# Will this change to a Trainium2 kernel pass its check?

The kernel runs 4 model parts in a row (lintf, samvit, mingru, tinystar) on the 8 cores of one Trainium2 chip. It is written with Tile and Bass and kept as a source tree under src/, which a build step joins into one file. The check builds it, runs it in the instruction-level simulator with the race detector on, and compares the outputs with a reference. The source before the change passes.

## The change

~~~diff
--- a/src/mingru/gates.py
+++ b/src/mingru/gates.py
@@ -13,8 +13,8 @@
     th, feed, side, keep, shut, trail, zs = (k.t["min_" + n] for n in ("th", "feed", "side", "keep", "shut", "trail", "zs"))
     (f, mf), (u, mu), (y, my) = project(k, s)
     m = s.act.activation(th[:], f, ACT.Tanh, bias=k.t["min_halfb"][:], scale=0.5, after=[mf], last=[k.banks[plan.F]])
-    ms = s.pool.tensor_scalar(shut[:], th[:], -0.5, 0.5, OP.mult, OP.add, after=[m])
-    mk = s.dve.tensor_scalar(keep[:], th[:], 0.5, 0.5, OP.mult, OP.add, after=[m])
+    ms = s.dve.tensor_scalar(shut[:], th[:], -0.5, 0.5, OP.mult, OP.add, after=[m])
+    mk = s.dve.tensor_scalar(keep[:], th[:], 0.5, 0.5, OP.mult, OP.add)
     my = s.act.activation(side[:], y, ACT.Silu, after=[my], last=[k.banks[plan.Y]])
     mu = s.dve.scalar_tensor_tensor(feed[:], u, vectors.column(k, "mingru_b_u"), shut[:], OP.add, OP.mult, after=[mu, ms], last=[k.banks[plan.U]])
     m = s.dve.tensor_tensor_scan(trail[:], keep[:], feed[:], 0.0, OP.mult, OP.add, after=[mk, mu])
--- a/src/schedule.py
+++ b/src/schedule.py
@@ -39,9 +39,10 @@
         groups[16:16] = [tin_loads.past(ins, "k"), tin_loads.past(ins, "v")]
         take = Stream(k, groups, ORDER).take
         pid = setup.first(k, take)
-        take(3)
+        take(1)
         sam_bias.load(k, k.sp, pid)
         vectors.load(k, "samvit", k.sp)
+        take(1)
         setup.zeros(k)
         lintf(k, take)
         samvit(k, take)
@@ -51,7 +52,7 @@
     with section(k, "lin_in") as s:
         state.run(k, s, norm_in.run(k, s, norm_in.stats(k, s)))
     exchange.all_gather(k, "state", k.t["lin_parts"][:], k.t["lin_part"][:].rearrange(FLAT), "R p c -> S p R c")
-    take(6, "sent lin_part")
+    take(7, "sent lin_part")
     vectors.load(k, "mingru", k.sp)
     vectors.load(k, "tinystar", k.sp)
     with section(k, "lin_q") as s:
@@ -115,6 +116,8 @@
     exchange.all_gather(k, "normed", k.t["min_h"][:], k.t["min_sh"][:].rearrange(FLAT), "R p c -> S p R c")
     exchange.all_gather(k, "x", k.t["min_x"][:], k.t["sam_y"][:, 0:4, :].rearrange(FLAT), "R p c -> S p R c")
     take(1, "min_h")
+    with section(k, "tin_pair_keys") as s:
+        tin_keys.pair_keys(k, s)
     with section(k, "sam_rows") as s:
         rows.to_rows(k, s, k.t["sam_y"], k.t["sam_rows"][:], sam_plan.ROWS)
         s.holds(k.t["sam_y"], k.t["sam_rows"], k.t["ident"])
@@ -134,10 +137,10 @@
     with section(k, "tin_turn") as s:
         tin_keys.turn(k, s, range(6))
     outputs.store(k, "y1")
+    with section(k, "tin_pair_values") as s:
+        tin_keys.pair_values(k, s)
     with section(k, "min_attend") as s:
         min_second.attend(k, s)
-    with section(k, "tin_values") as s:
-        tin_keys.pair_values(k, s)
     with section(k, "min_mlp") as s:
         min_second.mlp(k, s)
     tables.use(k, "ln_exp")
--- a/src/tinystar/keys.py
+++ b/src/tinystar/keys.py
@@ -14,28 +14,33 @@
     for name in ("q", "kn", "vn"):
         s.pool.memset(k.t["tin_" + name][:], 0.0)
     s.holds(m, *(k.t["tin_" + n] for n in ("q", "kn", "vn")))
+def pair_up(k, s, name, slot):
+    main = k.w[name].rearrange("p (c a) (j e) -> p c a j e", a=2, e=64)
+    dst = slot[:, 0:3840].rearrange("p (c j a e) -> p c j a e", c=PAIRS, j=MAIN, a=2)
+    for a in range(2):
+        s.pool.tensor_copy(dst[:, :, :, a, :], main[:, :, a])
+    k.w[name + "2"], k.w[name + "2_tail"] = dst, slot[:, 3840:4608].rearrange("p (c e) -> p c e", c=PAIRS)
+    s.holds(slot, k.slot_of[name])
+    return k.w[name + "2_tail"]
+def pair_keys(k, s):
+    tail = pair_up(k, s, "tin_k", k.slot_of["lin_wo"])
+    for a in (0, 64):
+        s.pool.tensor_copy(tail[:, :, a : a + 64], k.w["tin_k_tail"])
 def turn(k, s, pairs):
-    main, tail, kt, tt = k.w["tin_k"].rearrange("p b (j e) -> p b j e", e=64), k.w["tin_k_tail"], k.t["tin_kt"], k.t["tin_tt"]
+    main, tail, kt, tt = k.w["tin_k2"], k.w["tin_k2_tail"], k.t["tin_kt"], k.t["tin_tt"]
     free = {}
     for c in pairs:
         b = plan.TURN[c % 2]
         ps = bank(k, b, [P, 6, P], BF)
-        tiles = [(ps[a * 64 : a * 64 + 64, j, :], main[:, 2 * c + a, j, :]) for a in range(2) for j in range(MAIN)]
-        tiles += [(ps[a * 64 : a * 64 + 64, MAIN, :], tail[:, c, :]) for a in range(2)]
+        tiles = [(ps[:, j, :], main[:, c, j].rearrange("p a e -> p (a e)")) for j in range(MAIN)] + [(ps[:, MAIN, :], tail[:, c, :])]
         m = mm.transposes(s.pe, tiles, k.t["ident"][:], after=free.get(b, ()))
         copy = (s.dve.tensor_copy, s.act.copy)[c % 2]
         copy(kt[:, c], ps[:, 0:MAIN], after=[m])
         free[b] = [copy(tt[:, c], ps[:, MAIN])]
-    s.holds(kt, tt, k.t["ident"], k.slot_of["tin_k"], *(k.banks[b] for b in plan.TURN))
+    s.holds(kt, tt, k.t["ident"], k.slot_of["lin_wo"], *(k.banks[b] for b in plan.TURN))
 def pair_values(k, s):
-    main, tail, slot = k.w["tin_v"].rearrange("p (c a) (j e) -> p c a j e", a=2, e=64), k.w["tin_v_tail"], k.slot_of["tin_k"]
-    v2 = slot[:, 0:3840].rearrange("p (c j a e) -> p c j a e", c=PAIRS, j=MAIN, a=2)
-    v2_tail = slot[:, 3840:4608].rearrange("p (c e) -> p c e", c=PAIRS)
-    z = s.pool.memset(v2_tail, 0.0)
-    for a in range(2):
-        s.dve.tensor_copy(v2[:, :, :, a, :], main[:, :, a])
+    tail = pair_up(k, s, "tin_v", k.slot_of["tin_k"])
+    s.pool.memset(tail, 0.0)
     for a in (0, 64):
-        s.act.copy(v2_tail[a : a + 64, :, a : a + 64], tail[a : a + 64], after=[z])
-    k.w["tin_v2"], k.w["tin_v2_tail"] = v2, v2_tail
-    s.holds(slot, k.slot_of["tin_v"])
+        s.pool.tensor_copy(tail[a : a + 64, :, a : a + 64], k.w["tin_v_tail"][a : a + 64])
 
~~~

## Review

Nothing has been printed yet beyond the change itself, which touches gates.py, schedule.py and tinystar/keys.py. In what order does src/schedule.py run the sections and stream takes?

~~~text
$ cat -n src/schedule.py | sed -n '1,80p'
1	from contextlib import ExitStack
2	from src import outputs, setup
3	from src.common import arena, consts, exchange, mm, rows, tables, vectors
4	from src.common.kit import Kit
5	from src.common.section import section
6	from src.common.stream import Stream
7	from src.lintf import loads as lin_loads
8	from src.lintf import mix, norm_in, query, state
9	from src.lintf import plan as lin_plan
10	from src.lintf import second as lin_second
11	from src.mingru import gates, own, stats
12	from src.mingru import loads as min_loads
13	from src.mingru import plan as min_plan
14	from src.mingru import second as min_second
15	from src.samvit import attention as sam_attention
16	from src.samvit import bias as sam_bias
17	from src.samvit import loads as sam_loads
18	from src.samvit import plan as sam_plan
19	from src.samvit import project_in
20	from src.samvit import second as sam_second
21	from src.tinystar import attention as tin_attention
22	from src.tinystar import keys as tin_keys
23	from src.tinystar import loads as tin_loads
24	from src.tinystar import plan as tin_plan
25	from src.tinystar import queries
26	from src.tinystar import second as tin_second
27	SLOTS = 16
28	FLAT = "p a b -> p (a b)"
29	ORDER = [*range(16), 0, 6, 7, 8, 9, 10, 11, 12, 13, 1, 2]
30	PLANS = (consts.PLAN, vectors.PLAN, lin_plan.TENSORS, sam_plan.TENSORS, min_plan.TENSORS, tin_plan.TENSORS)
31	def run(tc, ins, outs):
32	    with ExitStack() as es:
33	        k = Kit(tc, ins, outs)
34	        es.enter_context(arena.placed(k, PLANS, SLOTS))
35	        k.gathers = outputs.gathers(k)
36	        es.enter_context(exchange.opened(k, k.gathers))
37	        es.enter_context(tc.manual_schedule())
38	        groups = [*lin_loads.loads(ins), *sam_loads.loads(ins), *min_loads.loads(ins), *tin_loads.loads(ins)]
39	        groups[16:16] = [tin_loads.past(ins, "k"), tin_loads.past(ins, "v")]
40	        take = Stream(k, groups, ORDER).take
41	        pid = setup.first(k, take)
42	        take(3)
43	        sam_bias.load(k, k.sp, pid)
44	        vectors.load(k, "samvit", k.sp)
45	        setup.zeros(k)
46	        lintf(k, take)
47	        samvit(k, take)
48	        mingru(k, take)
49	        tinystar(k, take)
50	def lintf(k, take):
51	    with section(k, "lin_in") as s:
52	        state.run(k, s, norm_in.run(k, s, norm_in.stats(k, s)))
53	    exchange.all_gather(k, "state", k.t["lin_parts"][:], k.t["lin_part"][:].rearrange(FLAT), "R p c -> S p R c")
54	    take(6, "sent lin_part")
55	    vectors.load(k, "mingru", k.sp)
56	    vectors.load(k, "tinystar", k.sp)
57	    with section(k, "lin_q") as s:
58	        query.run(k, s)
59	    with section(k, "cols_lintf") as s:
60	        vectors.columns(k, s, "lintf", 2)
61	    with section(k, "lin_attend1") as s:
62	        x2 = lin_second.output(k, s, 1, mix.mixed(k, s, 1, mix.state(k, s)))
63	        ready = lin_second.normed(k, s, 1, *x2)
64	        tables.use(k, "gelu")
65	        lin_second.down(k, s, 1, x2[0], lin_second.up(k, s, 1, ready))
66	    tables.use(k, "ln_exp")
67	    with section(k, "cols_samvit") as s:
68	        vectors.columns(k, s, "samvit", 3)
69	def lintf_first_half(k, part):
70	    if part == 0:
71	        with section(k, "lin_mixed0") as s:
72	            mix.mixed(k, s, 0)
73	    if part == 1:
74	        with section(k, "lin_norm0") as s:
75	            lin_second.normed(k, s, 0, *lin_second.output(k, s, 0, None))
76	    if part == 2:
77	        with section(k, "lin_up0") as s:
78	            lin_second.up(k, s, 0)
79	    if part == 3:
80	        with section(k, "lin_down0") as s:
~~~

What runs in the second half of src/schedule.py, where the changed pair sections are placed?

~~~text
$ cat -n src/schedule.py | sed -n '81,160p'
81	            rows.to_rows(k, s, k.t["lin_y0"], k.t["lin_rows0"][:], lin_plan.REST[0]["rows"], [lin_second.down(k, s, 0)])
82	            s.holds(k.t["lin_rows0"])
83	def samvit(k, take):
84	    with section(k, "sam_kv") as s:
85	        project_in.keys_values(k, s)
86	    exchange.pair_swap(k, "kv", [(k.t["sam_k"][:, 1], k.t["sam_k"][:, 0]), (k.t["sam_v"][64:128, :], k.t["sam_v"][0:64, :])])
87	    take(4)
88	    with section(k, "sam_q") as s:
89	        project_in.queries(k, s)
90	        rows.to_rows(k, s, k.t["lin_y1"], k.t["lin_rows1"][:], lin_plan.REST[1]["rows"])
91	        s.holds(k.t["lin_rows1"], k.t["lin_y1"])
92	    outputs.send(k, "y0", 1)
93	    lintf_first_half(k, 0)
94	    with section(k, "sam_attention") as s:
95	        sam_second.attend(k, s, sam_attention.run(k, s))
96	    exchange.pair_swap(k, "hidden_in", [(k.t["sam_hh"][:, 1], k.t["sam_hh"][:, 0])])
97	    take(6)
98	    lintf_first_half(k, 1)
99	    with section(k, "idle") as s:
100	        mm.idle(k, s, 7, sam_plan.UP[0])
101	    tables.use(k, "gelu")
102	    with section(k, "sam_mlp") as s:
103	        sam_second.mlp(k, s)
104	    exchange.pair_swap(k, "sums", [(k.t["sam_recv"][:], k.t["sam_send"][:])])
105	    lintf_first_half(k, 2)
106	    tables.use(k, "ln_exp")
107	    with section(k, "min_cols") as s:
108	        vectors.columns(k, s, "mingru", 0)
109	    with section(k, "min_gain") as s:
110	        stats.fold_gain(k, s)
111	def mingru(k, take):
112	    with section(k, "sam_finish") as s:
113	        stats.normed(k, s, sam_second.finish(k, s, 4))
114	    tables.use(k, "silu")
115	    exchange.all_gather(k, "normed", k.t["min_h"][:], k.t["min_sh"][:].rearrange(FLAT), "R p c -> S p R c")
116	    exchange.all_gather(k, "x", k.t["min_x"][:], k.t["sam_y"][:, 0:4, :].rearrange(FLAT), "R p c -> S p R c")
117	    take(1, "min_h")
118	    with section(k, "sam_rows") as s:
119	        rows.to_rows(k, s, k.t["sam_y"], k.t["sam_rows"][:], sam_plan.ROWS)
120	        s.holds(k.t["sam_y"], k.t["sam_rows"], k.t["ident"])
121	    with section(k, "tin_cols") as s:
122	        vectors.columns(k, s, "tinystar", 1)
123	    lintf_first_half(k, 3)
124	    with section(k, "min_gates") as s:
125	        gates.run(k, s)
126	    tables.use(k, "ln_exp")
127	    exchange.all_to_all(k, "z", k.t["min_z"][:], k.t["min_zs"][:].rearrange(FLAT), "R p (S c) -> S p R c")
128	    take(6, "sent min_zs")
129	    with section(k, "min_own") as s:
130	        own.run(k, s)
131	    outputs.send(k, "y1")
132	    outputs.send(k, "y0", 0)
133	    outputs.store(k, "y0")
134	    with section(k, "tin_turn") as s:
135	        tin_keys.turn(k, s, range(6))
136	    outputs.store(k, "y1")
137	    with section(k, "min_attend") as s:
138	        min_second.attend(k, s)
139	    with section(k, "tin_values") as s:
140	        tin_keys.pair_values(k, s)
141	    with section(k, "min_mlp") as s:
142	        min_second.mlp(k, s)
143	    tables.use(k, "ln_exp")
144	def tinystar(k, take):
145	    with section(k, "tin_attention") as s:
146	        ready = queries.normed(k, s)
147	        q = queries.spread_heads(k, s, ready)
148	        mk, mv = queries.new_key_value(k, s)
149	        p = tin_attention.probabilities(k, s, tin_attention.maxima(k, s, q, mk))
150	        tin_second.attend(k, s, tin_attention.values(k, s, p, mv))
151	    tables.use(k, "gelu")
152	    exchange.all_gather(k, "step", k.t["tin_hh"][:], k.t["tin_hn"][:].rearrange(FLAT), "R p c -> S p R c")
153	    with section(k, "min_rows") as s:
154	        rows.to_rows(k, s, k.t["min_y"], k.t["min_rows"][:], min_plan.ROWS)
155	        s.holds(k.t["min_y"], k.t["min_rows"], k.t["ident"])
156	    outputs.send(k, "y2")
157	    with section(k, "tin_mlp") as s:
158	        tin_second.mlp(k, s)
159	    exchange.all_to_all(k, "step_sums", k.t["tin_parts"][:], k.t["tin_part"][:].rearrange(FLAT), "R p (S c) -> S p R c")
160	    outputs.store(k, "y2")
~~~

The schedule imports Stream from src/common/stream.py. How does the stream assign groups to slots, and what does a take wait for?

~~~text
$ cat -n src/common/stream.py | sed -n '1,45p'
1	from math import prod
2	from src.common.arena import SLOT
3	from src.common.kit import P
4	RUN = 512
5	SEMS = 8
6	PATTERNS = {1: ("p (a) -> p a",), 2: ("p (a b) -> p a b",), 3: ("p (a b c) -> p a b c",)}
7	def whole(src, *shape):
8	    return [(lambda v: v, src)], shape
9	def strips(src, *shape):
10	    n = shape[-1]
11	    return [(lambda v, c=c: v[:, :, c : min(c + RUN, n)], src[:, :, c : min(c + RUN, n)]) for c in range(0, n, RUN)], shape
12	def cols(w, lo=0, hi=None):
13	    hi = w.shape[1] if hi is None else hi
14	    return strips(w[:, lo:hi].rearrange("(k p) n -> p k n", p=P), w.shape[0] // P, hi - lo)
15	def rows(w, lo, hi):
16	    return strips(w[lo * P : hi * P, :].rearrange("(k p) n -> p k n", p=P), hi - lo, w.shape[1])
17	def side_by_side(*ws):
18	    kk, n = ws[0].shape
19	    pieces = [(lambda v, i=i: v[:, :, i, :], w[:, :].rearrange("(k p) n -> p k n", p=P)) for i, w in enumerate(ws)]
20	    return pieces, (kk // P, len(ws), n)
21	class Stream:
22	    def __init__(self, k, groups, order):
23	        self.k, self.groups, self.order, self.next = k, list(groups), order, 0
24	        self.sems = [k.tc.alloc_semaphore(f"load{i}") for i in range(SEMS)]
25	    def load(self, queue, behind=()):
26	        k, i, group, sem = self.k, self.order[self.next], self.groups[self.next], self.sems[self.next % SEMS]
27	        slot, at, n, done = k.slots[i], 0, 0, {}
28	        with k.tc.tile_critical(name=f"load{self.next}", done=done):
29	            for name in behind:
30	                nop = queue.clobber_nop if name.startswith("sent ") else queue.keepalive_nop
31	                nop([queue.lower_ap(k.t[name.removeprefix("sent ")][:])])
32	            for name, (pieces, shape) in group:
33	                size = prod(shape)
34	                view = slot[:, at : at + size].rearrange(*PATTERNS[len(shape)], **dict(zip("abc", shape)))
35	                for select, src in pieces:
36	                    queue.dma_start(out=select(view), in_=src).then_inc(sem, 16)
37	                    n += 16
38	                k.w[name], k.slot_of[name] = view, slot
39	                at += size
40	            assert at <= SLOT, group
41	            done[(sem, n)] = [slot[:], *(k.t[name.removeprefix("sent ")][:] for name in behind)]
42	        self.next += 1
43	    def take(self, n, *behind, queue=None):
44	        for i in range(n):
45	            self.load(queue or self.k.sp, () if i else behind)
~~~

The stream code showed loads cycling over 8 semaphores and ORDER naming slots. The change moves the write of shut from pool to dve in gates.py and drops one after mark. Next, src/common/section.py: what do section, holds, after and last do with waits and releases?

~~~text
$ cat -n src/common/section.py | sed -n '1,40p'
1	from contextlib import contextmanager
2	NAMES = ("pe", "act", "dve", "pool")
3	class Lane:
4	    def __init__(self, name, engine, sem, done):
5	        self.engine, self.sem, self.done, self.n, self.passed = engine, sem, done, 0, {}
6	        self.serial = name == "pool"
7	    def wait(self, *marks):
8	        for lane, n in filter(None, marks):
9	            if self.passed.get(id(lane), 0) < n:
10	                self.engine.wait_ge(lane.sem, n)
11	                self.passed[id(lane)] = n
12	    def count(self, inst, last=()):
13	        inst.then_inc(self.sem, 1)
14	        self.n += 1
15	        if last:
16	            self.done.setdefault((self.sem, self.n), []).extend(t[:] for t in last)
17	        return self, self.n
18	    def __getattr__(self, name):
19	        call = getattr(self.engine, name)
20	        def counted(*args, after=(), last=(), **kw):
21	            self.wait(*after, (self, self.n) if self.serial else None)
22	            return self.count(call(*args, **kw), last)
23	        return counted
24	class Section:
25	    def __init__(self, k):
26	        self.done, self.held = {}, []
27	        self.lanes = [Lane(n, getattr(k, n), k.sems[n], self.done) for n in NAMES]
28	        self.pe, self.act, self.dve, self.pool = self.lanes
29	    def holds(self, *tensors):
30	        self.held += [t[:] for t in tensors]
31	    def close(self):
32	        for lane in self.lanes:
33	            if lane.n:
34	                self.done.setdefault((lane.sem, lane.n), []).extend(self.held)
35	@contextmanager
36	def section(k, name):
37	    s = Section(k)
38	    with k.tc.tile_critical(name=name, done=s.done):
39	        yield s
40	        s.close()
~~~

The section code showed that pool operations are serial in Section, that its call wrapper has the engine of the calling lane wait for the marks given in after, and that holds and last feed the done map. The change makes pair_up fill the lin_wo slot from tin_k. The schedule showed groups built from four loads modules with past k and v inserted at index 16. Which groups, with which weight names, does src/lintf/loads.py list?

~~~text
$ grep -rnE '\(\"[a-z]+_[a-z0-9_]+\"|return|def |for |\]' src/lintf/loads.py
2:def loads(ins):
3:    yield [("lin_wk", cols(ins["lintf_w_k"])), ("lin_wv", cols(ins["lintf_w_v"]))]
4:    yield [("lin_wq", cols(ins["lintf_w_q"])), ("lin_wo", cols(ins["lintf_w_o"]))]
5:    for i in range(2):
6:        yield [(f"lin_up{i}", cols(ins["lintf_w_mup"], i * 1024, i * 1024 + 1024))]
7:    for i in range(2):
8:        yield [(f"lin_down{i}", rows(ins["lintf_w_mdown"], i * 8, i * 8 + 8))]
~~~

schedule.py 39 puts tin_k and tin_v at indices 16 and 17, for which ORDER names slots 0 and 6. Next, src/tinystar/loads.py: what shapes do past and the later groups have?

~~~text
$ cat -n src/tinystar/loads.py | sed -n '1,13p'
1	from src.common.stream import cols, rows, side_by_side, whole
2	def cache(past):
3	    main = whole(past[:, 0, 0:640, :].rearrange("b (p j) e -> p b (j e)", j=5), 12, 320)
4	    tail = past[:, 0, 640:704, :].rearrange("(c a) p e -> a p c e", a=2)
5	    return main, ([(lambda v, a=a: v[a * 64 : a * 64 + 64], tail[a]) for a in range(2)], (6, 64))
6	def past(ins, c):
7	    main, tail = cache(ins[f"tinystar_{c}_past"])
8	    return [(f"tin_{c}", main), (f"tin_{c}_tail", tail)]
9	def loads(ins):
10	    yield [("tin_wq", cols(ins["tinystar_w_q"]))]
11	    yield [("tin_wkk", side_by_side(ins["tinystar_w_k"], ins["tinystar_w_k"])), ("tin_wv", cols(ins["tinystar_w_v"]))]
12	    yield [("tin_wo", cols(ins["tinystar_w_o"]))]
13	    yield [("tin_up0", cols(ins["tinystar_w_up"])), ("tin_down0", rows(ins["tinystar_w_down"], 0, 3))]
~~~

The lintf lines give six groups with lin_wq and lin_wo as group 1, so in slot 1 by ORDER, and ORDER lists slot 1 again at index 25. Open hazards: slot 1 being reloaded between the pair section and turn, the th wait in gates.py, pool order and semaphore counts. How many groups does src/samvit/loads.py yield?

~~~text
$ cat -n src/samvit/loads.py | sed -n '1,9p'
1	from src.common.stream import cols, rows
2	def loads(ins):
3	    for w in "kvq":
4	        yield [("sam_w" + w, cols(ins["samvit_w_" + w]))]
5	    yield [("sam_wo", cols(ins["samvit_w_o"]))]
6	    for i in range(2):
7	        yield [(f"sam_up{i}", cols(ins["samvit_w_up"], i * 768, i * 768 + 768))]
8	    for i in range(2):
9	        yield [(f"sam_down{i}", rows(ins["samvit_w_down"], i * 6, i * 6 + 6))]
~~~

Six lintf groups, two past groups and four tinystar groups have been read. How many groups does src/mingru/loads.py yield, which fixes the index at which tin_wo is loaded?

~~~text
$ cat -n src/mingru/loads.py | sed -n '1,9p'
1	from src.common.stream import cols, rows, side_by_side
2	def loads(ins):
3	    yield [("min_w3", side_by_side(*(ins["mingru_w_" + c] for c in "yuf")))]
4	    yield [("min_wo", rows(ins["mingru_w_o"], 0, 8))]
5	    for i in range(3):
6	        at = i * 512, i * 512 + 512
7	        yield [(f"min_gate{i}", cols(ins["mingru_w_mgate"], *at)), (f"min_up{i}", cols(ins["mingru_w_mup"], *at))]
8	    yield [("min_down0", rows(ins["mingru_w_mdown"], 0, 8))]
9	    yield [("min_down1", rows(ins["mingru_w_mdown"], 8, 12))]
~~~

Counts now: 6 lintf, 8 samvit, 2 past, 7 mingru and 4 tinystar groups make 27, so tin_wo is group 25 and goes to slot 1, the slot that pair_keys fills. Does any take, Stream or slots line beyond schedule.py alter this order?

~~~text
$ grep -rnE 'take\(|k\.slots|ORDER|Stream\(' src
src/schedule.py:29:ORDER = [*range(16), 0, 6, 7, 8, 9, 10, 11, 12, 13, 1, 2]
src/schedule.py:40:        take = Stream(k, groups, ORDER).take
src/schedule.py:42:        take(3)
src/schedule.py:54:    take(6, "sent lin_part")
src/schedule.py:87:    take(4)
src/schedule.py:97:    take(6)
src/schedule.py:117:    take(1, "min_h")
src/schedule.py:128:    take(6, "sent min_zs")
src/common/arena.py:38:        k.slots = [nc.alloc_sbuf_tensor_at(f"slot{i}", [P, SLOT], BF, offset=base + i * SLOT * 2) for i in range(slots)]
src/common/stream.py:27:        slot, at, n, done = k.slots[i], 0, 0, {}
src/common/stream.py:43:    def take(self, n, *behind, queue=None):
src/setup.py:13:    take(1, queue=k.act)
~~~

The take list is complete: changed counts 1, 1, 1, 7, 4, 6, 1, 6 put index 25 in the last take, ahead of tin_turn. The stream and section both open tile_critical with a done map. Which docs lines describe manual_schedule and done, and hence whether turn waits for the newest write of slot 1?

~~~text
$ grep -rnE 'manual_schedule|done=|tile_critical' docs
(library or docs, not printed)
~~~

The keys turned from slot 1 end in tin_kt and tin_tt. Next, src/tinystar/attention.py: how do the scores read tin_kt and tin_tt, and do they reach the output?

~~~text
$ cat -n src/tinystar/attention.py | sed -n '1,69p'
1	from src.common import mm, norm
2	from src.common.arena import bank
3	from src.common.kit import ACT, BF, OP, P, X
4	from src.tinystar import plan
5	from src.tinystar.config import KT, MAIN, N, PAIRS
6	TILES = (3, 3, 1)
7	def scores(k, s, g, after, less=None):
8	    kt, tt, q, kn, mask = (k.t["tin_" + n] for n in ("kt", "tt", "q", "kn", "masks"))
9	    out = bank(k, plan.S[g], [P, TILES[g], 144])
10	    qc = lambda c: q[:, c].rearrange("p a h -> p (a h)")
11	    mms = []
12	    if less is not None:
13	        for i in range(2):
14	            row = less[:, i, :].unsqueeze(1).broadcast_to([72, TILES[g], 72])
15	            mms.append((out[:, :, i * 72 : i * 72 + 72], k.t["ones"][0:72, :], row))
16	    for j in range(3 * g, min(3 * g + 3, MAIN)):
17	        mms += [(out[:, j % 3, c * 24 : c * 24 + 24], kt[:, c, j, :], qc(c)) for c in range(PAIRS)]
18	    if g == 1:
19	        mms += [(out[:, 2, c * 24 : c * 24 + 24], tt[:, c, :], qc(c)) for c in range(PAIRS)] + [(out[:, 2, :], k.t["ident"][:], mask[:, 0, :])]
20	    if g == 2:
21	        mms += [(out[:, 0, :], kn[:], q[:].rearrange("p c a h -> p (c a h)")), (out[:, 0, :], k.t["ident"][:], mask[:, 1, :])]
22	    return out, mm.chain(s.pe, mms, after=after)
23	def maxima(k, s, queries, new_key):
24	    m1, m2, m3, mx, d = (k.t["tin_" + n] for n in ("m1", "m2", "m3", "m", "d"))
25	    out, m = scores(k, s, 0, queries)
26	    a = s.dve.tensor_reduce(m1[:], out.rearrange("p j c -> p c j"), X, OP.max, after=[m])
27	    out, m = scores(k, s, 1, ())
28	    b = s.dve.tensor_reduce(m2[:], out.rearrange("p j c -> p c j"), X, OP.max, after=[m])
29	    out, m = scores(k, s, 2, [new_key])
30	    m = s.dve.tensor_tensor(m1[:], m1[:], m2[:], OP.max, after=[a, b, m])
31	    m = s.dve.tensor_tensor(m3[:], m1[:], out[:, 0, :], OP.max, after=[m])
32	    tp = bank(k, plan.MAX, [72, 2, P], BF)
33	    m = mm.transposes(s.pe, ((tp[:, i, :], m3[:, i * 72 : i * 72 + 72]) for i in range(2)), k.t["ident"][:], after=[m])
34	    m = s.dve.tensor_reduce(mx[:], tp, X, OP.max, negate=True, after=[m])
35	    diagonal = k.t["ident"][0:72, 0:72].unsqueeze(1).broadcast_to([72, 2, 72])
36	    m = s.dve.tensor_tensor(d[:], diagonal, mx[:].unsqueeze(2).broadcast_to([72, 2, 72]), OP.mult, after=[m])
37	    s.holds(m1, m2, m3, mx, d, k.banks[plan.MAX])
38	    return m
39	def probabilities(k, s, less):
40	    p, marks = k.t["tin_p"], []
41	    for g, n in enumerate(TILES):
42	        out, m = scores(k, s, g, [less], k.t["tin_d"])
43	        m = s.act.activation(p[:, 3 * g : 3 * g + n, :], out, ACT.Exp, after=[m])
44	        marks += [m] * n
45	    s.holds(p, *(k.t["tin_" + n] for n in ("kt", "tt", "q", "kn", "masks")), *(k.banks[b] for b in plan.S))
46	    return marks
47	def values(k, s, ready, new_value):
48	    p, vn, rinv, mix, tmp = (k.t["tin_" + n] for n in ("p", "vn", "rinv", "mix", "tmp"))
49	    main, tail = k.w["tin_v2"], k.w["tin_v2_tail"]
50	    den, out = bank(k, plan.DEN, [P, 144]), bank(k, plan.MIX, [P, 144])
51	    cols = lambda c: slice(c * 24, c * 24 + 24)
52	    mms = [(out[:, cols(c)], main[:, c, j].rearrange("p a e -> p (a e)"), p[:, j, cols(c)], [ready[j]]) for j in range(MAIN) for c in range(PAIRS)]
53	    mms += [(out[:, cols(c)], tail[:, c, :], p[:, 5, cols(c)], [ready[5]]) for c in range(PAIRS)]
54	    md = mm.chain(s.pe, ((den, k.t["ones"][:], p[:, j, :], [ready[j]]) for j in range(7)))
55	    m = mm.chain(s.pe, mms + [(out, vn[:], p[:, 6, :], [new_value])])
56	    md = norm.reciprocal(k, s, rinv[:], den, None, [md], last=[k.banks[plan.DEN]])
57	    cut = lambda t, a, u: t[a * 64 : a * 64 + 64, :].rearrange("p (c a t u) -> p a u t c", c=PAIRS, a=2, u=2)[:, a, u]
58	    mine = lambda a: mix[a * 64 : a * 64 + 64].rearrange("p t (c a) -> p a t c", a=2)
59	    after, marks = [m, md], []
60	    for a in range(2):
61	        after = [s.dve.tensor_tensor(tmp[a * 64 : a * 64 + 64], cut(out, a, 1 - a), cut(rinv, a, 1 - a), OP.mult, after=after)]
62	    across = bank(k, plan.ACROSS, [P, KT, PAIRS])
63	    m = mm.chain(s.pe, [(across, k.t["swap"][:], tmp[:])], after=after)
64	    for a in range(2):
65	        marks.append(s.dve.tensor_tensor(mine(a)[:, a], cut(out, a, a), cut(rinv, a, a), OP.mult))
66	    marks.append(s.act.copy(mine(0)[:, 1], across[0:64], after=[m]))
67	    marks.append(s.act.copy(mine(1)[:, 0], across[64:128]))
68	    s.holds(vn, rinv, mix, tmp, p, k.t["ones"], k.t["swap"], k.slot_of["tin_k"], *(k.banks[b] for b in (plan.MIX, plan.ACROSS)))
69	    return marks
~~~

The attention lines show tin_kt and tin_tt feeding the scores, with the softmax less the maximum. Docs grep pointed to 02-tile.md lines 118 to 184. What do lines 135 to 190 say of accesses to memory listed in done, and which wait turn gets after the load of slot 1?

~~~text
$ cat -n docs/trainium-docs/programming-models/02-tile.md | sed -n '135,190p'
(library or docs, not printed)
~~~

02-tile.md says that under done= Tile holds an instruction of the body until prior work on the tensors it touches is over, and that code after the section, where it depends on what the body did with a listed tile, is held until the values listed for that tile are reached; in a manual_schedule region without engines=, each engine issues in the written order. Slot 1 is thus ordered but overwritten. Does the check report wrong outputs?

## Verdict

1. The change pairs keys into the lin_wo slot in a new section after take(1, "min_h"), lets turn read them there, pairs values on pool, and moves shut to dve.
2. Placement: lin_wo is group 1, so slot 1 (lintf/loads.py 4, ORDER at schedule.py 29). Groups are 6 lintf + 8 samvit + 2 past + 7 mingru + 4 tinystar = 27, so tin_wo is index 25, and ORDER[25] is 1.
3. Takes after the change are 1+1+1+7+4+6+1 = 21, so take(6, "sent min_zs") issues indices 21 to 26. It stands after tin_pair_keys and before tin_turn.
4. Before, turn read tin_k in slot 0, which ORDER gives to no later load. Now tin_wo replaces the paired keys.
5. No race: pair_keys holds slot 1, stream.py 41 lists it in done, and Tile makes the load wait for the pairing and turn wait for the load. turn thus transposes tin_wo into tin_kt and tin_tt, which the scores read (attention.py 17, 19).
6. Closed: keep follows shut's wait on the same dve lane (section.py 7-11); pool operations are serial; the paired layout transposes to the same rows; pair_values overwrites slot 0 after pair_keys, on pool.
7. Shifted early loads keep index, slot and semaphore.
8. Result: finite but wrong keys, so wrong tinystar output.

Forecast: wrong values.

## The check

~~~text
tile_stack_lintf_samvit_mingru_tinystar.py: 48 modules, 1436 lines
Relative error of output 0 in the simulator: 2.576e-03
Relative error of output 1 in the simulator: 3.557e-03
Relative error of output 2 in the simulator: 4.698e-03
Relative error of output 3 in the simulator: 1.054e-01
E   AssertionError: relative error 1.054258e-01 > 2e-2 in output 3
E   assert 0.10542576980055253 < 0.02
1 failed
~~~

## Finding the cause

The run gave 1.054e-01 against 2e-2 in output 3, while outputs 0 to 2 passed, which fits keys overwritten in slot 1. A slot with no later load and no later reader is wanted. In src/lintf/second.py, which functions read lin_wo, lin_up1, lin_down0 and lin_down1?

~~~text
$ cat -n src/lintf/second.py | sed -n '1,32p'
1	from src.common import gelu, mm, norm, project
2	from src.common.kit import OP, P
3	from src.lintf import plan
4	from src.lintf.config import EPS, HT, KT, N, WIDTH
5	def output(k, s, half, mixed):
6	    b = plan.REST[half]
7	    x, mix, x2, x2b = k.t["lin_x"], k.t["lin_mix"], k.t["lin_x2"], k.t["lin_x2b"]
8	    residual = lambda m: (x[:, m * P : (m + 1) * P], k.t["ident"][:, half * N : half * N + N])
9	    w = mm.column_blocks([k.w["lin_wo"]], KT)
10	    out, m = project.project(k, s, b["out"], w, lambda kt: mix[:, kt, :], KT, KT, N, "lintf_b_o", residual, ready=lambda kt: [mixed])
11	    mm.idle(k, s, half, b["norm"][0])
12	    xb, xf = project.split_sum(k, s, "lin", out, b["out"], [m])
13	    s.holds(x, mix, x2, x2b, k.t["ident"], k.t["vec_lintf"], k.slot_of["lin_wo"])
14	    return xf, xb
15	def normed(k, s, half, xf, xb):
16	    b, x2, x2b = plan.REST[half], k.t["lin_x2"], k.t["lin_x2b"]
17	    ready = norm.feature_norm(k, s, "lin", x2[:], x2b[:], k.t["lin_hn"], range(KT), WIDTH, EPS, "lintf_g_m", "lintf_b_m", b["norm"], (xf, xb), idle=(3 * half, 4 * half, b["up"][0]))
18	    s.holds(x2, x2b, *(k.t["lin_" + n] for n in ("sq", "c", "t", "rstd", "hn")), k.t["ones"], k.t[EPS], k.t["cols_lintf"])
19	    return ready
20	def up(k, s, half, ready=(None,) * KT):
21	    h, hid = k.t["lin_hn"], k.t["lin_hid"]
22	    w = mm.column_blocks([k.w["lin_up0"], k.w["lin_up1"]], 8)
23	    marks = gelu.up(k, s, lambda kt: h[:, kt, :], ready, w, KT, HT, N, "lintf_b_mup", plan.REST[half]["up"], hid)
24	    s.holds(h, hid, k.t["ident"], k.t["vec_lintf"], k.slot_of["lin_up0"], k.slot_of["lin_up1"])
25	    return marks
26	def down(k, s, half, xf=None, ready=(None,) * HT):
27	    b, hid, y = plan.REST[half]["down"], k.t["lin_hid"], k.t[f"lin_y{half}"]
28	    w = mm.row_blocks([k.w["lin_down0"], k.w["lin_down1"]], 8)
29	    (out,), (m,) = gelu.down(k, s, hid, ready, w, HT, KT, N, "lintf_b_mdown", [b])
30	    m = s.dve.tensor_tensor(y[:], out, k.t["lin_x2"][:], OP.add, after=[m, xf], last=[k.banks[b]])
31	    s.holds(hid, y, k.t["lin_x2"], k.t["ident"], k.t["vec_lintf"], k.slot_of["lin_down0"], k.slot_of["lin_down1"])
32	    return m
~~~

The parts of lintf_first_half run at 0, 1, 2 before mingru and 3 inside it in the unchanged file. In the changed tree, which lines name lin_up0, lin_up1, ORDER or the lin_wo slot, and does any reader of lin_up1 come after the pair section?

~~~text
$ grep -rnE 'lin_up|ORDER|"lin_wo"|lin_second\.up|pair_keys|take\(|lintf_first_half\(' src
src/tinystar/keys.py:25:def pair_keys(k, s):
src/tinystar/keys.py:26:    tail = pair_up(k, s, "tin_k", k.slot_of["lin_wo"])
src/tinystar/keys.py:40:    s.holds(kt, tt, k.t["ident"], k.slot_of["lin_wo"], *(k.banks[b] for b in plan.TURN))
src/schedule.py:29:ORDER = [*range(16), 0, 6, 7, 8, 9, 10, 11, 12, 13, 1, 2]
src/schedule.py:40:        take = Stream(k, groups, ORDER).take
src/schedule.py:42:        take(1)
src/schedule.py:45:        take(1)
src/schedule.py:55:    take(7, "sent lin_part")
src/schedule.py:66:        lin_second.down(k, s, 1, x2[0], lin_second.up(k, s, 1, ready))
src/schedule.py:70:def lintf_first_half(k, part):
src/schedule.py:78:        with section(k, "lin_up0") as s:
src/schedule.py:79:            lin_second.up(k, s, 0)
src/schedule.py:88:    take(4)
src/schedule.py:94:    lintf_first_half(k, 0)
src/schedule.py:98:    take(6)
src/schedule.py:99:    lintf_first_half(k, 1)
src/schedule.py:106:    lintf_first_half(k, 2)
src/schedule.py:118:    take(1, "min_h")
src/schedule.py:119:    with section(k, "tin_pair_keys") as s:
src/schedule.py:120:        tin_keys.pair_keys(k, s)
src/schedule.py:126:    lintf_first_half(k, 3)
src/schedule.py:131:    take(6, "sent min_zs")
src/common/stream.py:43:    def take(self, n, *behind, queue=None):
src/setup.py:13:    take(1, queue=k.act)
src/lintf/loads.py:4:    yield [("lin_wq", cols(ins["lintf_w_q"])), ("lin_wo", cols(ins["lintf_w_o"]))]
src/lintf/loads.py:6:        yield [(f"lin_up{i}", cols(ins["lintf_w_mup"], i * 1024, i * 1024 + 1024))]
src/lintf/second.py:9:    w = mm.column_blocks([k.w["lin_wo"]], KT)
src/lintf/second.py:13:    s.holds(x, mix, x2, x2b, k.t["ident"], k.t["vec_lintf"], k.slot_of["lin_wo"])
src/lintf/second.py:22:    w = mm.column_blocks([k.w["lin_up0"], k.w["lin_up1"]], 8)
src/lintf/second.py:24:    s.holds(h, hid, k.t["ident"], k.t["vec_lintf"], k.slot_of["lin_up0"], k.slot_of["lin_up1"])
~~~

Those lines showed that slot 3, group 3, is lin_up1, read by lin_second.up at schedule.py 66 and 79, both ahead of the pair section, and that ORDER lists slot 3 once. Does the kernel pass when tin_wo is loaded into slot 3 and the paired keys keep slot 1?

The message names output 3, the tinystar output, with relative error 1.054e-01 against 2e-2; outputs 0 to 2 are within bounds. keys.py 26 writes the paired keys into the lin_wo slot, which is slot 1 because lin_wo is in group 1. Index 25 of ORDER at schedule.py 29 is 1 as well, and group 25 of the 27 is tin_wo. The last take, at schedule.py 131, issues indices 21 to 26, after pair_keys at schedule.py 119-120 and before the tin_turn section. Tile orders all three accesses, so no race shows, but turn transposes tin_wo in place of the paired keys into tin_kt and tin_tt. The line of the change that set it off is the call of pair_up with the lin_wo slot.

~~~diff
--- a/src/schedule.py
+++ b/src/schedule.py
@@ -26,7 +26,7 @@
 from src.tinystar import second as tin_second
 SLOTS = 16
 FLAT = "p a b -> p (a b)"
-ORDER = [*range(16), 0, 6, 7, 8, 9, 10, 11, 12, 13, 1, 2]
+ORDER = [*range(16), 0, 6, 7, 8, 9, 10, 11, 12, 13, 3, 2]
 PLANS = (consts.PLAN, vectors.PLAN, lin_plan.TENSORS, sam_plan.TENSORS, min_plan.TENSORS, tin_plan.TENSORS)
 def run(tc, ins, outs):
     with ExitStack() as es:
~~~

The check passes. Slot 1 keeps the paired keys until turn has read them, tin_wo goes to slot 3 after the last reader of lin_up1, and output 3 likely falls under 2e-2 while outputs 0 to 2 keep their errors.

~~~text
tile_stack_lintf_samvit_mingru_tinystar.py: 48 modules, 1436 lines
Relative error of output 0 in the simulator: 2.576e-03
Relative error of output 1 in the simulator: 3.557e-03
Relative error of output 2 in the simulator: 4.698e-03
Relative error of output 3 in the simulator: 5.226e-03
1 passed
~~~

## Why

In src/tinystar/keys.py the change writes the paired keys into the lin_wo slot, slot 1, in a section after take(1, "min_h"). ORDER in src/schedule.py also gave slot 1 to load 25, tin_wo, which take(6, "sent min_zs") issues before tin_turn. So turn, which fills tin_kt and tin_tt, read slot 1 after tin_wo had overwritten the keys, and output 3 had relative error 1.054e-01 against 2e-2. With the one edit of ORDER's entry 25 from 1 to 3, output 3 fell to 5.226e-03 and the check passed, the other errors unchanged. The runs do not separate the shares of tin_kt and tin_tt in the error. In these runs, keys in a slot reloaded before turn read them gave wrong values, while keys in a slot with no load between their writing and that read held.

Read before the verdict: src/schedule.py:1-80, src/schedule.py:81-160, src/common/stream.py:1-45, src/common/section.py:1-40, src/tinystar/loads.py:1-13, src/samvit/loads.py:1-9, src/mingru/loads.py:1-9, src/tinystar/attention.py:1-69, docs/trainium-docs/programming-models/02-tile.md:135-190.
